# Will this change to a Trainium2 kernel pass its check?

The kernel runs 3 model parts in a row (beit, dsv2, gptneo) on the 8 cores of one Trainium2 chip. It is written with Tile and Bass and kept as a source tree under src/, which a build step joins into one file. The check builds it, runs it in the instruction-level simulator with the race detector on, and compares the outputs with a reference. The source before the change passes.

## The change

~~~diff
--- a/src/beit/loads.py
+++ b/src/beit/loads.py
@@ -15,8 +15,4 @@
     for name, row, key in (("bor", t.bor, "b_o"), ("lsr", t.lsr, "ls_a")):
         out["beit." + name] = (row[:], ins["beit_" + key][:].unsqueeze(0), row)
     return out
-def own_rows(t, ins, pid):
-    x = ins["beit_x"][bass.ds(pid * 64, 64), :]
-    for n in range(2):
-        yield t.xown[64 * n:64 * n + 64, :], x[:, 512 * n:512 * n + 512]
 
--- a/src/beit/out_proj.py
+++ b/src/beit/out_proj.py
@@ -1,15 +1,24 @@
+import concourse.bass as bass
 from concourse import mybir
 from src.beit.config import TILES
 from src.common.consts import first_column
 from src.common.norms import inv_root
 from src.common.order import NUMBER
-from src.common.pe import turn
+from src.common.pe import accumulate, turn
 from src.common.sems import RING
 ALU = mybir.AluOpType
 ACT = mybir.ActivationFunctionType
 def spread(nc, arena, c, bank, row, stop=True):
     for n in range(2):
         mm = nc.tensor.matmul(arena.banks[bank][64 * n:64 * n + 64, :], c.ones[0:1, 0:64], row[:, n * 512:(n + 1) * 512], start=True, stop=stop)
+    return mm
+def choose(nc, c, t, s, pid):
+    nc.vector.memset(t.sel[:], 0.0).then_inc(s.dve, 1)
+    nc.vector.wait_ge(s.dve, 1)
+    nc.vector.tensor_copy(t.sel[:, bass.ds(pid // 2, 1), :], c.eye[:, bass.ds(pid % 2 * 64, 64)].unsqueeze(1)).then_inc(s.dve, 1)
+def own_rows(nc, arena, t):
+    for n in range(2):
+        mm = accumulate(nc, arena.banks[5][64 * n:64 * n + 64, :], ((t.sel[:, i, :], t.x[:, i, n * 512:(n + 1) * 512]) for i in range(4)))
     return mm
 def vectors(nc, arena, c, t, s):
     bd, ls = first_column("beit_b_down"), first_column("beit_ls_m")
@@ -23,18 +32,17 @@
 def project(nc, arena, c, t, s):
     load = NUMBER["beit.wo"]
     nc.tensor.wait_ge(s.ring[load % RING], 16 * (load // RING + 1))
-    spread(nc, arena, c, 5, t.bor, stop=False)
+    spread(nc, arena, c, 4, t.bor, stop=False)
     for k in range(8):
         for n in range(2):
-            mm = nc.tensor.matmul(arena.banks[5][64 * n:64 * n + 64, :], t.mixr[:, k, :], t.wo[:, k, n * 512:(n + 1) * 512],
+            mm = nc.tensor.matmul(arena.banks[4][64 * n:64 * n + 64, :], t.mixr[:, k, :], t.wo[:, k, n * 512:(n + 1) * 512],
                                   start=False, stop=k == 7)
         if k in (0, 7):
             mm.then_inc(s.pe, 1)
-    nc.vector.wait_ge(s.rows, 64)
     nc.vector.wait_ge(s.pe, 2)
-    nc.vector.tensor_tensor(t.x1[:], arena.bank(5), t.lsa[:], ALU.mult).then_inc(s.dve, 1)
+    nc.vector.tensor_tensor(t.x1[:], arena.bank(4), t.lsa[:], ALU.mult).then_inc(s.dve, 1)
     nc.vector.wait_ge(s.dve, 1)
-    nc.vector.tensor_tensor(t.x1[:], t.x1[:], t.xown[:], ALU.add).then_inc(s.dve, 1)
+    nc.vector.tensor_tensor(t.x1[:], t.x1[:], arena.bank(5), ALU.add).then_inc(s.dve, 1)
     nc.vector.wait_ge(s.dve, 2)
     nc.vector.bn_stats(t.stats[:, 0, 0, :], t.x1[:]).then_inc(s.dve, 1)
     nc.vector.wait_ge(s.dve, 3)
--- a/src/beit/plan.py
+++ b/src/beit/plan.py
@@ -18,7 +18,6 @@
     "beit.p": ("act", 2048, [128, 3, 512], BF16),
     "beit.x1": ("down", 16384, [128, 512], F32),
     "beit.hn": ("down", 18432, [128, 512], BF16),
-    "beit.xown": ("up", 0, [128, 512], BF16),
     "beit.lsa": ("up", 1024, [128, 512], BF16),
     "beit.bor": ("up", 2048, [1, 1024], BF16),
     "beit.lsr": ("up", 4096, [1, 1024], BF16),
@@ -47,6 +46,7 @@
     "beit.yrow3": ("const", 7296, [128, 1024], BF16),
     "beit.sq": ("act", 6656, [128, 8, 64], BF16),
     "beit.rinv": ("act", 7680, [128, 64], F32),
+    "beit.sel": ("act", 7168, [128, 4, 64], BF16),
     "beit.stats": ("act", 13312, [128, 4, 2, 6], F32),
     "beit.aggr": ("act", 13504, [128, 4, 2], F32),
     "beit.small": ("act", 13568, [128, 64], F32),
--- a/src/beit/stages.py
+++ b/src/beit/stages.py
@@ -9,26 +9,31 @@
 def flat(x):
     return x[:].rearrange("p r k c -> p r (k c)")
 def start(k):
-    nc, t, d = k.nc, k.b, k.d
+    nc, c, s, t, d = k.nc, k.c, k.s, k.b, k.d
     nc.scalar.preload_act_table_set("natural_log_exp_and_others")
     done = {}
     with k.tc.tile_critical(name="loads_in", done=done):
-        at = k.load(done, "beit.x0", "beit.lsr")
-        pid = nc.sync.partition_id()
-        at = stream.rows(nc, k.s, done, (*loads.own_rows(t, k.ins, pid), *dsv2_loads.own_rows(d, k.ins, pid)), [t.xown, d.kcs], at)
-        at = k.load(done, "dsv2.wqr", "dsv2.wqr", at)
-        at = stream.rows(nc, k.s, done, dsv2_loads.own_tiles(d, k.ins, pid), [d.gown, d.wkvo], at)
-        k.load(done, "beit.wo", "dsv2.lift", at)
-    consts.build(nc, k.c)
-    with k.tc.tile_critical(name="pid", done={(k.s.pool, 1): [], (k.s.dve, 1): []}):
+        k.load(done, "beit.x0", "dsv2.grow")
+    with k.tc.tile_critical(name="pid", done={(s.pool, 1): [], (s.dve, 1): []}):
         k.pid, k.on_dve = nc.gpsimd.partition_id(), nc.vector.partition_id()
-        nc.gpsimd.nop().then_inc(k.s.pool, 1)
-        nc.vector.nop().then_inc(k.s.dve, 1)
+        nc.gpsimd.nop().then_inc(s.pool, 1)
+        nc.vector.nop().then_inc(s.dve, 1)
+    consts.build(nc, c)
+    done = {}
+    with k.tc.tile_critical(name="own", done=done):
+        out_proj.choose(nc, c, t, s, k.on_dve)
+        stream.own(nc, s, done, dsv2_loads.own_tiles(d, k.ins, k.pid), d.wkvo, "beit.x3")
+        done[(s.dve, 2)] = [t.sel[:], c.eye[:]]
 def vectors(k):
     arena, c, s, t, done = k.arena, k.c, k.s, k.b, {}
     with k.tc.tile_critical(name="beit_vec", done=done):
         at = out_proj.vectors(k.nc, arena, c, t, s)
         settle(done, s, at, [t.lsa, t.lsr, t.bls, c.cols_a, c.ones, arena.banks[3]])
+def own_rows(k):
+    t, done = k.b, {}
+    with k.tc.tile_critical(name="beit_own", done=done):
+        out_proj.own_rows(k.nc, k.arena, t).then_inc(k.s.pe, 1)
+        done[(k.s.pe, 1)] = [t.sel[:], t.x[:], k.arena.banks[5][:]]
 def attention(k):
     nc, tc, arena, c, s, t = k.nc, k.tc, k.arena, k.c, k.s, k.b
     done = {}
@@ -47,29 +52,30 @@
     land = [t.mixr, t.hall0, t.hall1, t.yall0, t.yall1, t.yall2, t.yall3, k.d.hT, k.d.rall, k.d.wkv]
     with tc.collective(replica_groups=EVERY, shared_outs=[x[:] for x in land], sems=13) as cc:
         scatter(cc, 0, t.mixr[:], t.mixT[:], "R p (S c) -> S p R c")
+        own_rows(k)
         dsv2.fold(k)
         gather(cc, 12, k.d.wkv[:], k.d.wkvs[:])
         vectors(k)
         done = {}
         with tc.tile_critical(name="beit_out", done=done):
             nc.sync.wait_ge(s.pe, 1)
-            k.load(done, "beit.wdn", "dsv2.wg0")
-            warm(nc, arena, c, 4, 8)
+            k.load(done, "beit.wdn", "dsv2.lift")
+            warm(nc, arena, c, 6, 8)
             at = out_proj.project(nc, arena, c, t, s)
-            warm(nc, arena, c, 4, 8)
+            warm(nc, arena, c, 6, 8)
             at = out_proj.norm(nc, arena, c, t, s, at)
             done[(s.act, at[1])] = [t.hs0[:]]
             done[(s.dve, at[2])] = [t.hs1[:]]
             at = out_proj.turn_residual(nc, arena, c, t, s, at)
-            settle(done, s, at, [t.mixr, t.wo, t.lsa, t.xown, t.bor, t.x1, t.stats, t.aggr, t.small, t.hn, t.x1bT, t.bls, c.eye, c.eye32, c.halves, c.ones,
-                                 c.cols_a, c.eps6, *[arena.banks[i] for i in (0, 2, 3, 4, 5, 7)]])
+            settle(done, s, at, [t.mixr, t.wo, t.lsa, t.bor, t.x1, t.stats, t.aggr, t.small, t.hn, t.x1bT, t.bls, c.eye, c.eye32, c.halves, c.ones,
+                                 c.cols_a, c.eps6, *[arena.banks[i] for i in (0, 2, 3, 4, 5, 6, 7)]])
         for p in range(2):
             gather(cc, 1 + p, flat((t.hall0, t.hall1)[p]), (t.hs0, t.hs1)[p][:].rearrange("p k c -> p (k c)"))
         dsv2.tables(k)
         done = {}
         with tc.tile_critical(name="beit_mlp", done=done):
             nc.sync.wait_ge(s.pe, 1)
-            k.load(done, "dsv2.wo", "dsv2.wg2")
+            k.load(done, "dsv2.wo", "dsv2.wg0")
             warm(nc, arena, c, 6, 12)
             at = mlp.up(nc, arena, c, t, s)
             done[(s.pe, at[0])] = [t.wup[:], t.hall0[:], t.hall1[:]]
--- a/src/common/order.py
+++ b/src/common/order.py
@@ -1,11 +1,10 @@
 ORDER = (
-    "beit.x0", "beit.x1", "beit.x2", "beit.x3", "beit.wq", "beit.wk", "beit.wv", "beit.hank0", "beit.hank1", "beit.bor", "beit.lsr",
-    "dsv2.wqr", "beit.wo", "beit.wup",
-    "dsv2.cos", "dsv2.sin", "dsv2.grow", "dsv2.lift",
-    "beit.wdn", "dsv2.wg0",
-    "dsv2.wo", "dsv2.wg2",
-    "gptneo.k0", "gptneo.k1", "dsv2.wu0", "dsv2.wu2",
-    "dsv2.wg1", "dsv2.wu1", "dsv2.sg1", "dsv2.su1", "dsv2.wd0", "dsv2.wd1", "dsv2.wd2", "dsv2.wd3",
+    "beit.x0", "beit.x1", "beit.x2", "beit.x3", "beit.wq", "beit.wk", "beit.wv", "beit.hank0", "beit.hank1", "dsv2.wqr", "beit.wo", "beit.wup",
+    "beit.bor", "beit.lsr", "dsv2.cos", "dsv2.sin", "dsv2.grow",
+    "beit.wdn", "dsv2.lift",
+    "dsv2.wo", "dsv2.wg0",
+    "gptneo.k0", "gptneo.k1", "dsv2.wu0",
+    "dsv2.wg2", "dsv2.wu2", "dsv2.wg1", "dsv2.wu1", "dsv2.sg1", "dsv2.su1", "dsv2.wd0", "dsv2.wd1", "dsv2.wd2", "dsv2.wd3",
     "gptneo.wq", "gptneo.wk", "gptneo.wv", "gptneo.v0", "gptneo.v1", "gptneo.wo",
 )
 NUMBER = {name: n for n, name in enumerate(ORDER)}
--- a/src/common/sems.py
+++ b/src/common/sems.py
@@ -2,7 +2,7 @@
 class Sems:
     def __init__(self, tc):
         self.pe, self.act, self.dve, self.pool, self.sp = (tc.alloc_semaphore(n) for n in ("pe", "act", "dve", "pool", "sp"))
-        self.rows = tc.alloc_semaphore("rows")
+        self.own = tc.alloc_semaphore("own")
         self.first = tc.alloc_semaphore("first")
         self.cols_a, self.cols_b = tc.alloc_semaphore("cols_a"), tc.alloc_semaphore("cols_b")
         self.ring = [tc.alloc_semaphore(f"ring{i}") for i in range(RING)]
--- a/src/common/stream.py
+++ b/src/common/stream.py
@@ -10,10 +10,10 @@
         nc.sync.nop().then_inc(s.sp, 1)
         done[(s.sp, at + i + 1)] = [tensor[:]]
     return at + len(numbers)
-def rows(nc, s, done, pairs, tensors, at):
+def own(nc, s, done, pairs, tensor, behind):
+    nc.gpsimd.wait_ge(s.ring[NUMBER[behind] % RING], 16 * (NUMBER[behind] // RING + 1))
     for dst, src in pairs:
-        nc.sync.dma_start(dst, src).then_inc(s.rows, 16)
-    nc.sync.nop().then_inc(s.sp, 1)
-    done[(s.sp, at + 1)] = [x[:] for x in tensors]
-    return at + 1
+        nc.gpsimd.dma_start(dst, src).then_inc(s.own, 16)
+    nc.gpsimd.nop().then_inc(s.pool, 1)
+    done[(s.pool, 1)] = [tensor[:]]
 
--- a/src/dsv2/loads.py
+++ b/src/dsv2/loads.py
@@ -20,13 +20,7 @@
         out["dsv2." + name] = (t.cst[:, n, :], ins["dsv2_" + name][:, :].rearrange("(p i) c -> p (i c)", i=3), t.cst)
     out["dsv2.grow"] = (t.grow[:], ins["dsv2_gates"][:, 0].unsqueeze(0), t.grow)
     return out
-def own_rows(t, ins, pid):
-    own = bass.ds((pid * 64 + 256) % 384, 64)
-    for q, name in ((0, "cos"), (3, "sin")):
-        yield t.kcs[:, q * 32:(q + 1) * 32], ins["dsv2_" + name][own, :]
 def own_tiles(t, ins, pid):
     for n in range(2):
-        rows = bass.ds(pid * 128 + 1024 * n, 128)
-        yield t.gown[:, n:n + 1], ins["dsv2_g_a"][rows].unsqueeze(1)
-        yield t.wkvo[:, n, :], ins["dsv2_w_kv"][rows, :]
+        yield t.wkvo[:, n, :], ins["dsv2_w_kv"][bass.ds(pid * 128 + 1024 * n, 128), :]
 
--- a/src/dsv2/plan.py
+++ b/src/dsv2/plan.py
@@ -12,12 +12,13 @@
     "dsv2.wd": ("down", 0, [128, 7, 2048], BF16),
     "dsv2.diag": ("act", 2048, [128, 16, 128], BF16),
     "dsv2.down": ("act", 6144, [128, 2, 128], BF16),
-    "dsv2.gown": ("const", 9984, [128, 2], BF16),
-    "dsv2.gownf": ("const", 10016, [128, 2], F32),
+    "dsv2.gown": ("const", 9984, [128, 2], F32),
     "dsv2.qtab": ("const", 3200, [128, 384], F32),
     "dsv2.cs": ("const", 4736, [128, 3, 128], BF16),
     "dsv2.kcs": ("const", 5504, [64, 128], BF16),
-    "dsv2.cst": ("const", 7936, [128, 2, 96], BF16),
+    "dsv2.cst": ("const", 7296, [128, 2, 96], BF16),
+    "dsv2.tab": ("const", 7680, [128, 384], BF16),
+    "dsv2.town": ("const", 8448, [128, 64], BF16),
     "dsv2.grow": ("const", 8960, [1, 384], BF16),
     "dsv2.gates": ("const", 5760, [128, 2, 384], BF16),
     "dsv2.lsrc": ("const", 7296, [128, 5, 64], BF16),
--- a/src/dsv2/stages.py
+++ b/src/dsv2/stages.py
@@ -15,7 +15,7 @@
         done = {}
         with tc.tile_critical(name="dsv2_entry", done=done):
             nc.sync.wait_ge(s.pe, 3)
-            k.load(done, "gptneo.k0", "dsv2.wu2")
+            k.load(done, "gptneo.k0", "dsv2.wu0")
             at = latents.norm(nc, arena, c, t, s)
             query.piece(nc, arena, t, 0)
             query.piece(nc, arena, t, 1)
@@ -61,7 +61,7 @@
     done = {}
     with tc.tile_critical(name="dsv2_up", done=done):
         nc.sync.wait_ge(s.pe, 1)
-        k.load(done, "dsv2.wg1", "gptneo.wo")
+        k.load(done, "dsv2.wg2", "gptneo.wo")
         warm(nc, arena, c, 7, 8)
         at = hidden.up(nc, arena, c, t, s)
         settle(done, s, at, [t.xg0, t.xg1, t.wg, t.wu, t.ssall, t.rst, t.rstg, t.gates, t.t1, t.t2, t.sil, t.hid, c.ones, c.eye, c.ones32,
--- a/src/dsv2/start.py
+++ b/src/dsv2/start.py
@@ -3,8 +3,8 @@
 def fold(k):
     s, t, done = k.s, k.d, {}
     with k.tc.tile_critical(name="dsv2_fold", done=done):
-        at = weights.fold_own(k.nc, k.arena, k.c, t, s, (0, 0, 0, 0))
-        settle(done, s, at, [t.gown, t.gownf, t.down, t.wkvo, t.wkvs, k.c.eye, k.arena.banks[3], k.arena.banks[7]])
+        at = weights.fold_own(k.nc, k.arena, k.c, t, s, k.on_dve, (0, 0, 0, 0))
+        settle(done, s, at, [t.gown, t.down, t.wkvo, t.wkvs, k.c.eye, k.c.cols_b, k.arena.banks[3], k.arena.banks[7]])
     done = {}
     with k.tc.tile_critical(name="dsv2_fold_q", done=done):
         at = weights.fold_query(k.nc, k.arena, k.c, t, s)
@@ -12,8 +12,8 @@
 def tables(k):
     s, t, done = k.s, k.d, {}
     with k.tc.tile_critical(name="dsv2_tables", done=done):
-        at = weights.tables(k.nc, k.arena, k.c, t, s, config.SCALE)
-        settle(done, s, at, [t.cs, t.cst, t.kcs, t.grow, t.gates, t.qtab, k.c.eye, k.c.ones, k.arena.banks[1], k.arena.banks[7]])
+        at = weights.tables(k.nc, k.arena, k.c, t, s, config.SCALE, k.on_dve)
+        settle(done, s, at, [t.cs, t.cst, t.kcs, t.tab, t.town, t.grow, t.gates, t.qtab, k.c.eye, k.c.ones, k.arena.banks[1], k.arena.banks[7]])
 def landing(k):
     return [k.d.hT[:, p, :, :, :] for p in range(4)]
 
--- a/src/dsv2/weights.py
+++ b/src/dsv2/weights.py
@@ -1,3 +1,4 @@
+import concourse.bass as bass
 from concourse import mybir
 from src.common.consts import first_column
 from src.common.order import NUMBER
@@ -30,15 +31,16 @@
     nc.vector.tensor_copy(w[:, :, :, 192:224], w[:, :, :, 160:192])
     nc.vector.tensor_copy(w[:, :, :, 224:256], w[:, :, :, 128:160]).then_inc(s.dve, 1)
     return 8, 4, 13, 0
-def fold_own(nc, arena, c, t, s, at):
+def fold_own(nc, arena, c, t, s, pid, at):
     pe, act, dve, pool = at
-    nc.vector.wait_ge(s.rows, 128)
-    nc.vector.tensor_copy(t.gownf[:], t.gown[:]).then_inc(s.dve, 1)
+    g = first_column("dsv2_g_a")
+    gains = c.cols_b[:, g:g + 16].rearrange("p (n k) -> p n k", n=2)
+    nc.vector.tensor_copy(t.gown[:].unsqueeze(2), gains[:, :, bass.ds(pid, 1)]).then_inc(s.dve, 1)
     nc.vector.wait_ge(s.dve, dve + 1)
     for n in range(2):
-        last = nc.vector.tensor_scalar(t.down[:, n, :], c.eye[:], t.gownf[:, n:n + 1], None, ALU.mult)
+        last = nc.vector.tensor_scalar(t.down[:, n, :], c.eye[:], t.gown[:, n:n + 1], None, ALU.mult)
     last.then_inc(s.dve, 1)
-    nc.tensor.wait_ge(s.rows, 128)
+    nc.tensor.wait_ge(s.own, 32)
     nc.tensor.wait_ge(s.dve, dve + 2)
     for bank, cols in ((7, slice(0, 512)), (3, slice(512, 576))):
         out = arena.bank(bank, cols.stop - cols.start)
@@ -48,7 +50,7 @@
     nc.vector.wait_ge(s.pe, pe + 2)
     empty(nc, s, False, t.wkvs[:, 512:576], arena.bank(3, 64))
     return pe + 2, act + 1, dve + 3, pool
-def tables(nc, arena, c, t, s, scale):
+def tables(nc, arena, c, t, s, scale, pid):
     for name, engine in (("grow", nc.tensor), ("cos", nc.vector), ("sin", nc.vector)):
         load = NUMBER["dsv2." + name]
         engine.wait_ge(s.ring[load % RING], 16 * (load // RING + 1))
@@ -58,9 +60,6 @@
     nc.vector.tensor_copy(t.cs[:, :, 0:64].rearrange("p i (d c) -> p i d c", d=2), cos.unsqueeze(2).broadcast_to([128, 3, 2, 32]))
     nc.vector.tensor_copy(t.cs[:, :, 96:128], sin)
     nc.vector.tensor_scalar(t.cs[:, :, 64:96], sin, -1.0, None, ALU.mult).then_inc(s.dve, 1)
-    nc.vector.wait_ge(s.rows, 64)
-    nc.vector.tensor_copy(t.kcs[:, 32:64], t.kcs[:, 0:32])
-    nc.vector.tensor_scalar(t.kcs[:, 64:96], t.kcs[:, 96:128], -1.0, None, ALU.mult)
     nc.vector.memset(t.gates[64:128, 1, :], 1.0)
     out = arena.bank16(7)
     nc.tensor.wait_ge(s.dve, 1)
@@ -69,7 +68,14 @@
     nc.vector.tensor_copy(t.gates[:, 0, :], gates)
     nc.vector.tensor_copy(t.gates[0:64, 1, :], gates[0:64, :])
     nc.vector.wait_ge(s.pe, 2)
-    nc.vector.tensor_scalar(t.qtab[:].rearrange("c (p i) -> c i p", i=3), out[:, 0:384].rearrange("c (i p) -> c i p", i=3),
-                            scale, None, ALU.mult).then_inc(s.dve, 1)
-    return 2, 0, 2, 0
+    nc.vector.tensor_copy(t.tab[:].rearrange("c (p i) -> c i p", i=3), out[:, 0:384].rearrange("c (i p) -> c i p", i=3)).then_inc(s.dve, 1)
+    nc.vector.wait_ge(s.dve, 2)
+    nc.vector.tensor_copy(t.town[:], t.tab[:, bass.ds((pid * 64 + 256) % 384, 64)]).then_inc(s.dve, 1)
+    nc.tensor.wait_ge(s.dve, 3)
+    own = arena.bank16(7)[0:64, 384:512]
+    nc.tensor.transpose(own, t.town[:], c.eye[:]).then_inc(s.pe, 1)
+    nc.vector.tensor_scalar(t.qtab[:], t.tab[:], scale, None, ALU.mult)
+    nc.vector.wait_ge(s.pe, 3)
+    nc.vector.tensor_copy(t.kcs[:], own).then_inc(s.dve, 1)
+    return 3, 0, 4, 0
 
~~~

## Review

Nothing has been read yet beyond the change itself. The first lines wanted are those of src/beit/stages.py before the change: which tile_critical blocks surround loads_in, pid, attention and the collective, and what does each settle?

~~~text
$ cat -n src/beit/stages.py | sed -n '1,80p'
1	from src.beit import attention as mix
2	from src.beit import finish, loads, mlp, norm_in, out_proj, qkv
3	from src.common import consts, stream
4	from src.common.exchange import EVERY, gather, scatter
5	from src.common.sems import settle
6	from src.common.warm import warm
7	from src.dsv2 import loads as dsv2_loads
8	from src.dsv2 import start as dsv2
9	def flat(x):
10	    return x[:].rearrange("p r k c -> p r (k c)")
11	def start(k):
12	    nc, t, d = k.nc, k.b, k.d
13	    nc.scalar.preload_act_table_set("natural_log_exp_and_others")
14	    done = {}
15	    with k.tc.tile_critical(name="loads_in", done=done):
16	        at = k.load(done, "beit.x0", "beit.lsr")
17	        pid = nc.sync.partition_id()
18	        at = stream.rows(nc, k.s, done, (*loads.own_rows(t, k.ins, pid), *dsv2_loads.own_rows(d, k.ins, pid)), [t.xown, d.kcs], at)
19	        at = k.load(done, "dsv2.wqr", "dsv2.wqr", at)
20	        at = stream.rows(nc, k.s, done, dsv2_loads.own_tiles(d, k.ins, pid), [d.gown, d.wkvo], at)
21	        k.load(done, "beit.wo", "dsv2.lift", at)
22	    consts.build(nc, k.c)
23	    with k.tc.tile_critical(name="pid", done={(k.s.pool, 1): [], (k.s.dve, 1): []}):
24	        k.pid, k.on_dve = nc.gpsimd.partition_id(), nc.vector.partition_id()
25	        nc.gpsimd.nop().then_inc(k.s.pool, 1)
26	        nc.vector.nop().then_inc(k.s.dve, 1)
27	def vectors(k):
28	    arena, c, s, t, done = k.arena, k.c, k.s, k.b, {}
29	    with k.tc.tile_critical(name="beit_vec", done=done):
30	        at = out_proj.vectors(k.nc, arena, c, t, s)
31	        settle(done, s, at, [t.lsa, t.lsr, t.bls, c.cols_a, c.ones, arena.banks[3]])
32	def attention(k):
33	    nc, tc, arena, c, s, t = k.nc, k.tc, k.arena, k.c, k.s, k.b
34	    done = {}
35	    with tc.tile_critical(name="beit_in", done=done):
36	        warm(nc, arena, c, 5, 12)
37	        consts.load_first(nc, c, s, k.ins)
38	        consts.load_columns(nc, c, s, k.ins)
39	        at = norm_in.run(nc, arena, c, t, s)
40	        done.update({(s.dve, at[2] + 1): [c.cols_a[:]], (s.dve, at[2] + 3): [c.cols_b[:]]})
41	        at = qkv.run(nc, arena, c, t, s, at)
42	        at = mix.run(nc, arena, c, t, s, at)
43	        settle(done, s, at, [t.x, t.h, t.hT, t.stats, t.aggr, t.small, t.wq, t.wk, t.wv, t.qT, t.kT, t.v, t.p, t.pt, t.mixT, t.hank,
44	                             t.gb, c.eye, c.flip, c.ones, c.first, c.rows_a, c.rows_b, c.eps6, *arena.banks])
45	def feed_forward(k):
46	    nc, tc, arena, c, s, t = k.nc, k.tc, k.arena, k.c, k.s, k.b
47	    land = [t.mixr, t.hall0, t.hall1, t.yall0, t.yall1, t.yall2, t.yall3, k.d.hT, k.d.rall, k.d.wkv]
48	    with tc.collective(replica_groups=EVERY, shared_outs=[x[:] for x in land], sems=13) as cc:
49	        scatter(cc, 0, t.mixr[:], t.mixT[:], "R p (S c) -> S p R c")
50	        dsv2.fold(k)
51	        gather(cc, 12, k.d.wkv[:], k.d.wkvs[:])
52	        vectors(k)
53	        done = {}
54	        with tc.tile_critical(name="beit_out", done=done):
55	            nc.sync.wait_ge(s.pe, 1)
56	            k.load(done, "beit.wdn", "dsv2.wg0")
57	            warm(nc, arena, c, 4, 8)
58	            at = out_proj.project(nc, arena, c, t, s)
59	            warm(nc, arena, c, 4, 8)
60	            at = out_proj.norm(nc, arena, c, t, s, at)
61	            done[(s.act, at[1])] = [t.hs0[:]]
62	            done[(s.dve, at[2])] = [t.hs1[:]]
63	            at = out_proj.turn_residual(nc, arena, c, t, s, at)
64	            settle(done, s, at, [t.mixr, t.wo, t.lsa, t.xown, t.bor, t.x1, t.stats, t.aggr, t.small, t.hn, t.x1bT, t.bls, c.eye, c.eye32, c.halves, c.ones,
65	                                 c.cols_a, c.eps6, *[arena.banks[i] for i in (0, 2, 3, 4, 5, 7)]])
66	        for p in range(2):
67	            gather(cc, 1 + p, flat((t.hall0, t.hall1)[p]), (t.hs0, t.hs1)[p][:].rearrange("p k c -> p (k c)"))
68	        dsv2.tables(k)
69	        done = {}
70	        with tc.tile_critical(name="beit_mlp", done=done):
71	            nc.sync.wait_ge(s.pe, 1)
72	            k.load(done, "dsv2.wo", "dsv2.wg2")
73	            warm(nc, arena, c, 6, 12)
74	            at = mlp.up(nc, arena, c, t, s)
75	            done[(s.pe, at[0])] = [t.wup[:], t.hall0[:], t.hall1[:]]
76	            at = mlp.down(nc, arena, t, s, at)
77	            for p, y in enumerate((t.ysrc0, t.ysrc1, t.ysrc2, t.ysrc3)):
78	                done.setdefault((s.act, at[1] - 6 + 2 * p), []).append(y[:])
79	            settle(done, s, at, [t.wdn, t.hid, c.cols_a, c.ones, c.eye, *arena.banks])
80	        for p in range(4):
~~~

The lines show loads_in, consts.build, pid, beit_in, then fold, vectors and beit_out; attention settles arena.banks as a whole. The changed start adds block own, and sel lies at act 7168. Hazards: sel against sq or other act tiles, bank 5, t.x lifetime, const bytes of tab and town, ring order. Which tiles of src/beit/plan.py share those bytes?

~~~text
$ cat -n src/beit/plan.py | sed -n '1,75p'
1	from src.common.arena import BF16, F32
2	TABLE = {
3	    "beit.wq": ("early", 0, [128, 8, 128], BF16),
4	    "beit.wk": ("early", 2048, [128, 8, 128], BF16),
5	    "beit.wv": ("early", 4096, [128, 8, 128], BF16),
6	    "beit.wo": ("early", 6144, [128, 8, 1024], BF16),
7	    "beit.wup": ("early", 22528, [128, 8, 512], BF16),
8	    "beit.wdn": ("early", 30720, [128, 4, 1024], BF16),
9	    "beit.hank": ("early", 38912, [128, 2, 896], BF16),
10	    "beit.x": ("down", 0, [128, 4, 1024], BF16),
11	    "beit.h": ("down", 8192, [128, 4, 1024], BF16),
12	    "beit.hT": ("down", 16384, [128, 8, 512], BF16),
13	    "beit.qT": ("down", 24576, [128, 512], BF16),
14	    "beit.kT": ("down", 25600, [128, 512], BF16),
15	    "beit.v": ("down", 26624, [128, 4, 128], BF16),
16	    "beit.mixT": ("down", 27648, [128, 512], BF16),
17	    "beit.pt": ("down", 8192, [128, 2, 4, 512], BF16),
18	    "beit.p": ("act", 2048, [128, 3, 512], BF16),
19	    "beit.x1": ("down", 16384, [128, 512], F32),
20	    "beit.hn": ("down", 18432, [128, 512], BF16),
21	    "beit.xown": ("up", 0, [128, 512], BF16),
22	    "beit.lsa": ("up", 1024, [128, 512], BF16),
23	    "beit.bor": ("up", 2048, [1, 1024], BF16),
24	    "beit.lsr": ("up", 4096, [1, 1024], BF16),
25	    "beit.hs0": ("act", 8192, [128, 4, 64], BF16),
26	    "beit.hs1": ("act", 8704, [128, 4, 64], BF16),
27	    "beit.x1bT": ("act", 9216, [128, 8, 64], F32),
28	    "beit.hall0": ("up", 10240, [128, 8, 4, 64], BF16),
29	    "beit.hall1": ("up", 14336, [128, 8, 4, 64], BF16),
30	    "beit.yall0": ("up", 18432, [128, 8, 2, 64], BF16),
31	    "beit.yall1": ("up", 20480, [128, 8, 2, 64], BF16),
32	    "beit.yall2": ("up", 22528, [128, 8, 2, 64], BF16),
33	    "beit.yall3": ("up", 24576, [128, 8, 2, 64], BF16),
34	    "beit.mixr": ("up", 26624, [128, 8, 64], BF16),
35	    "beit.ysrc0": ("down", 8192, [128, 8, 2, 64], BF16),
36	    "beit.ysrc1": ("down", 10240, [128, 8, 2, 64], BF16),
37	    "beit.ysrc2": ("down", 12288, [128, 8, 2, 64], BF16),
38	    "beit.ysrc3": ("down", 14336, [128, 8, 2, 64], BF16),
39	    "beit.hid": ("down", 24576, [128, 4, 512], BF16),
40	    "beit.y0p0": ("act", 8192, [128, 2, 64], BF16),
41	    "beit.y0p1": ("act", 8448, [128, 2, 64], BF16),
42	    "beit.y0p2": ("act", 8704, [128, 2, 64], BF16),
43	    "beit.y0p3": ("act", 8960, [128, 2, 64], BF16),
44	    "beit.yrow0": ("act", 8448, [128, 1024], BF16),
45	    "beit.yrow1": ("act", 10496, [128, 1024], BF16),
46	    "beit.yrow2": ("raw", 27648, [128, 1024], BF16),
47	    "beit.yrow3": ("const", 7296, [128, 1024], BF16),
48	    "beit.sq": ("act", 6656, [128, 8, 64], BF16),
49	    "beit.rinv": ("act", 7680, [128, 64], F32),
50	    "beit.stats": ("act", 13312, [128, 4, 2, 6], F32),
51	    "beit.aggr": ("act", 13504, [128, 4, 2], F32),
52	    "beit.small": ("act", 13568, [128, 64], F32),
53	    "beit.gb": ("act", 13856, [128, 2, 8], F32),
54	    "beit.bls": ("act", 13824, [128, 8], F32),
55	}
~~~

Inside this table sel at act 7168 to 7680 meets sq at act 6656 to 7680, while p ends at 5120; sq's user is still unread, as are tiles of the other plans. Which dsv2 tiles lie at act 7168 to 7680 and at const 7296 to 8576?

~~~text
$ cat -n src/dsv2/plan.py | sed -n '1,80p'
1	from src.common.arena import BF16, F32
2	TABLE = {
3	    "dsv2.wqr": ("raw", 0, [128, 16, 384], BF16),
4	    "dsv2.wkv": ("raw", 12288, [128, 8, 576], BF16),
5	    "dsv2.wkvo": ("raw", 21504, [128, 2, 576], BF16),
6	    "dsv2.wkvs": ("raw", 23808, [128, 576], BF16),
7	    "dsv2.wqc": ("attn", 0, [128, 8, 512], BF16),
8	    "dsv2.lift": ("attn", 17408, [128, 4, 512], BF16),
9	    "dsv2.wo": ("attn", 21504, [128, 16, 256], BF16),
10	    "dsv2.wg": ("gate", 0, [128, 16, 880], BF16),
11	    "dsv2.wu": ("up", 0, [128, 16, 880], BF16),
12	    "dsv2.wd": ("down", 0, [128, 7, 2048], BF16),
13	    "dsv2.diag": ("act", 2048, [128, 16, 128], BF16),
14	    "dsv2.down": ("act", 6144, [128, 2, 128], BF16),
15	    "dsv2.gown": ("const", 9984, [128, 2], BF16),
16	    "dsv2.gownf": ("const", 10016, [128, 2], F32),
17	    "dsv2.qtab": ("const", 3200, [128, 384], F32),
18	    "dsv2.cs": ("const", 4736, [128, 3, 128], BF16),
19	    "dsv2.kcs": ("const", 5504, [64, 128], BF16),
20	    "dsv2.cst": ("const", 7936, [128, 2, 96], BF16),
21	    "dsv2.grow": ("const", 8960, [1, 384], BF16),
22	    "dsv2.gates": ("const", 5760, [128, 2, 384], BF16),
23	    "dsv2.lsrc": ("const", 7296, [128, 5, 64], BF16),
24	    "dsv2.latn": ("const", 7936, [64, 512], BF16),
25	    "dsv2.krot": ("const", 8960, [64, 2, 64], BF16),
26	    "dsv2.ktmp": ("const", 9216, [64, 2, 64], F32),
27	    "dsv2.small": ("const", 9728, [128, 64], F32),
28	    "dsv2.hT": ("attn", 8192, [128, 4, 8, 2, 64], BF16),
29	    "dsv2.rall": ("act", 0, [1, 8, 64], F32),
30	    "dsv2.rq": ("act", 2048, [128, 384], F32),
31	    "dsv2.lat": ("early", 8192, [128, 8, 5, 64], BF16),
32	    "dsv2.mix0": ("early", 13312, [128, 8, 384], BF16),
33	    "dsv2.mix1": ("early", 19456, [128, 8, 384], BF16),
34	    "dsv2.resid": ("early", 25600, [128, 6, 2, 64], BF16),
35	    "dsv2.qn": ("early", 27648, [128, 2, 384], BF16),
36	    "dsv2.qr": ("early", 29184, [128, 2, 384], BF16),
37	    "dsv2.kn": ("early", 30720, [128, 2, 384], BF16),
38	    "dsv2.v": ("early", 32256, [128, 3, 256], BF16),
39	    "dsv2.pt": ("early", 33792, [128, 2, 3, 384], BF16),
40	    "dsv2.p": ("early", 38400, [128, 3, 384], BF16),
41	    "dsv2.latv": ("act", 2048, [128, 4, 384], BF16),
42	    "dsv2.mixs0": ("act", 5120, [128, 384], BF16),
43	    "dsv2.mixs1": ("act", 5888, [128, 384], BF16),
44	    "dsv2.x2T": ("raw", 24576, [128, 2, 384], F32),
45	    "dsv2.residg": ("act", 6656, [128, 2, 384], BF16),
46	    "dsv2.xgs0": ("early", 35328, [128, 192], BF16),
47	    "dsv2.xgs1": ("early", 35712, [128, 192], BF16),
48	    "dsv2.xgs2": ("early", 36096, [128, 384], BF16),
49	    "dsv2.sq": ("early", 36864, [128, 2, 384], BF16),
50	    "dsv2.ssrow": ("early", 38400, [1, 384], F32),
51	    "dsv2.x2n": ("act", 5376, [128, 3, 256], F32),
52	    "dsv2.xg0": ("early", 0, [128, 8, 384], BF16),
53	    "dsv2.xg1": ("early", 6144, [128, 8, 384], BF16),
54	    "dsv2.ssall": ("early", 40960, [8, 384], F32),
55	    "dsv2.rst": ("early", 27648, [128, 384], F32),
56	    "dsv2.rstg": ("early", 29184, [128, 2, 384], F32),
57	    "dsv2.t1": ("early", 32256, [128, 2, 384], F32),
58	    "dsv2.t2": ("early", 35328, [128, 2, 384], F32),
59	    "dsv2.sil": ("early", 38400, [128, 2, 384], BF16),
60	    "dsv2.hid": ("act", 0, [128, 7, 384], BF16),
61	    "dsv2.ysrc0": ("early", 13312, [128, 2048], BF16),
62	    "dsv2.ysrc1": ("early", 17408, [128, 2048], BF16),
63	    "dsv2.ysrc2": ("early", 21504, [128, 2048], BF16),
64	    "dsv2.yall0": ("gate", 0, [128, 8, 256], BF16),
65	    "dsv2.yall1": ("gate", 4096, [128, 8, 256], BF16),
66	    "dsv2.y16all": ("gate", 12288, [128, 8, 256], BF16),
67	    "dsv2.y1all0": ("up", 0, [128, 8, 256], BF16),
68	    "dsv2.y1all1": ("up", 4096, [128, 8, 256], BF16),
69	    "dsv2.y1all2": ("up", 8192, [128, 8, 256], BF16),
70	    "dsv2.four": ("up", 12288, [128, 4, 256], F32),
71	    "dsv2.y16s": ("gate", 22016, [128, 16, 16], BF16),
72	    "dsv2.y1n0": ("gate", 25088, [128, 256], BF16),
73	    "dsv2.y1n1": ("gate", 25600, [128, 256], BF16),
74	    "dsv2.y1n2": ("gate", 26112, [128, 256], BF16),
75	}
~~~

The tiles of every other file are still open. Which other entries stand in act and const, how does the arena hand out tiles, and where are the constant tiles placed?

~~~text
$ grep -rnE '\("(act|const)", [0-9]+|class |def |alloc_|release|\.psum|banks' src/common
src/common/warm.py:1:def warm(nc, arena, c, bank, n):
src/common/arena.py:16:class Arena:
src/common/arena.py:17:    def __init__(self, nc):
src/common/arena.py:19:        slab = nc.alloc_sbuf_tensor("arena", [P, END - BASE - 64], mybir.dt.uint8)
src/common/arena.py:21:        self.banks = [nc.alloc_psum_tensor(f"bank{i}", [P, 512], F32) for i in range(8)]
src/common/arena.py:22:    def place(self, name, region, at, shape, dtype=BF16):
src/common/arena.py:28:        return self.nc.alloc_sbuf_tensor_at(name, list(shape), dtype, offset=BASE + first + at)
src/common/arena.py:29:    def bank(self, i, cols=512, rows=P):
src/common/arena.py:30:        return self.banks[i][0:rows, 0:cols]
src/common/arena.py:31:    def bank16(self, i):
src/common/arena.py:32:        return self.banks[i][:, :].bitcast(BF16)
src/common/arena.py:33:class Names:
src/common/arena.py:34:    def __init__(self, arena, table):
src/common/stream.py:3:def issue(nc, s, loads, done, first, last, at=0):
src/common/stream.py:13:def rows(nc, s, done, pairs, tensors, at):
src/common/counts.py:1:class Counts:
src/common/counts.py:3:    def __init__(self, s):
src/common/counts.py:6:    def mark(self, engine, inst):
src/common/counts.py:10:    def last(self):
src/common/counts.py:12:def finish(done, mark, *tensors):
src/common/consts.py:6:    "const.eye": ("const", 0, [P, P], BF16),
src/common/consts.py:7:    "const.flip": ("const", 256, [P, P], BF16),
src/common/consts.py:8:    "const.ones": ("const", 512, [P, P], BF16),
src/common/consts.py:9:    "const.mask": ("const", 768, [P, P], BF16),
src/common/consts.py:10:    "const.eye32": ("const", 1024, [P, P], F32),
src/common/consts.py:11:    "const.ones32": ("const", 1536, [P, P], F32),
src/common/consts.py:12:    "const.halves": ("const", 10240, [P, P], F32),
src/common/consts.py:13:    "const.rows_a": ("const", 2048, [P, P], BF16),
src/common/consts.py:14:    "const.rows_b": ("const", 2304, [P, P], BF16),
src/common/consts.py:15:    "const.cols_a": ("const", 2560, [P, 64], F32),
src/common/consts.py:16:    "const.cols_b": ("const", 2816, [P, 64], F32),
src/common/consts.py:17:    "const.first": ("const", 3136, [P, 2, 8], BF16),
src/common/consts.py:18:    "const.eps6": ("const", 3072, [P, 1], F32),
src/common/consts.py:19:    "const.eps5": ("const", 3104, [P, 1], F32),
src/common/consts.py:26:def first_column(name):
src/common/consts.py:34:def build(nc, c):
src/common/consts.py:48:def load_columns(nc, c, s, ins):
src/common/consts.py:54:def load_first(nc, c, s, ins):
src/common/consts.py:57:def turn_columns(nc, arena, c, s, group, bank):
src/common/consts.py:62:def keep_columns(nc, arena, c, s, group, bank):
(59 lines in all)
~~~

At act 7168 to 7680 the dsv2 table shows residg (6656 to 8192) and x2n (5376 to 8448), while down ends at 6656 and diag at 6144; const 7296 to 8576 is shared by lsrc and latn. The grep shows place adding a region offset. How far apart are the regions?

~~~text
$ cat -n src/common/arena.py | sed -n '1,50p'
1	from concourse import mybir
2	BF16, F32 = mybir.dt.bfloat16, mybir.dt.float32
3	P = 128
4	BASE, END = 16640, 229344
5	REGIONS = {
6	    "const": (0, 10752),
7	    "gate": (10752, 28160),
8	    "up": (38912, 28160),
9	    "down": (67072, 28672),
10	    "attn": (95744, 29696),
11	    "raw": (125440, 30720),
12	    "early": (156160, 42496),
13	    "act": (198656, 13984),
14	}
15	assert all(a + n <= END - BASE for a, n in REGIONS.values())
16	class Arena:
17	    def __init__(self, nc):
18	        self.nc = nc
19	        slab = nc.alloc_sbuf_tensor("arena", [P, END - BASE - 64], mybir.dt.uint8)
20	        assert slab is not None
21	        self.banks = [nc.alloc_psum_tensor(f"bank{i}", [P, 512], F32) for i in range(8)]
22	    def place(self, name, region, at, shape, dtype=BF16):
23	        first, room = REGIONS[region]
24	        size = (2 if dtype == BF16 else 4)
25	        for n in shape[1:]:
26	            size *= n
27	        assert at % 32 == 0 and at + size <= room, f"{name}: {at} + {size} bytes in {region} of {room}"
28	        return self.nc.alloc_sbuf_tensor_at(name, list(shape), dtype, offset=BASE + first + at)
29	    def bank(self, i, cols=512, rows=P):
30	        return self.banks[i][0:rows, 0:cols]
31	    def bank16(self, i):
32	        return self.banks[i][:, :].bitcast(BF16)
33	class Names:
34	    def __init__(self, arena, table):
35	        for name, (region, at, shape, dtype) in table.items():
36	            setattr(self, name.split(".")[1], arena.place(name, region, at, shape, dtype))
~~~

What do issue, accumulate, settle, load, load_columns and the ring size look like, and which code moves the partition of beit_x into tiles?

~~~text
$ grep -rnE . src/common/stream.py
1:from src.common.order import NUMBER, ORDER
2:from src.common.sems import RING
3:def issue(nc, s, loads, done, first, last, at=0):
4:    numbers = range(NUMBER[first], NUMBER[last] + 1)
5:    for i, n in enumerate(numbers):
6:        dst, src, tensor = loads[ORDER[n]]
7:        if n >= RING:
8:            nc.sync.wait_ge(s.ring[n % RING], 16 * (n // RING))
9:        nc.sync.dma_start(dst, src).then_inc(s.ring[n % RING], 16)
10:        nc.sync.nop().then_inc(s.sp, 1)
11:        done[(s.sp, at + i + 1)] = [tensor[:]]
12:    return at + len(numbers)
13:def rows(nc, s, done, pairs, tensors, at):
14:    for dst, src in pairs:
15:        nc.sync.dma_start(dst, src).then_inc(s.rows, 16)
16:    nc.sync.nop().then_inc(s.sp, 1)
17:    done[(s.sp, at + 1)] = [x[:] for x in tensors]
18:    return at + 1
~~~

The whole weights file of dsv2 decides the changed tables and fold_own. Which banks, semaphore counts and waits do fold_query, fold_own and tables use before the change?

~~~text
$ cat -n src/dsv2/weights.py | sed -n '1,78p'
1	from concourse import mybir
2	from src.common.consts import first_column
3	from src.common.order import NUMBER
4	from src.common.pe import accumulate, empty, turn
5	from src.common.sems import RING
6	ALU = mybir.AluOpType
7	def diagonals(nc, c, t, s):
8	    g = first_column("dsv2_g_a")
9	    for k in range(8):
10	        for j in (k, 8 + k):
11	            d = nc.vector.tensor_scalar(t.diag[:, j, :], c.eye[:], c.cols_b[:, g + j:g + j + 1], None, ALU.mult)
12	        d.then_inc(s.dve, 1)
13	    return 0, 0, 8, 0
14	def fold_query(nc, arena, c, t, s):
15	    load = NUMBER["dsv2.wqr"]
16	    nc.tensor.wait_ge(s.ring[load % RING], 16 * (load // RING + 1))
17	    diagonals(nc, c, t, s)
18	    for k in range(8):
19	        out = arena.bank((0, 2, 1, 6)[k % 4], 384)
20	        if k >= 4:
21	            nc.tensor.wait_ge((s.act, s.dve)[k % 2], k // 2 - 1 + 8 * (k % 2))
22	        nc.tensor.wait_ge(s.dve, k + 1)
23	        nc.tensor.matmul(out, t.diag[:, k, :], t.wqr[:, k, :], start=True, stop=False)
24	        nc.tensor.matmul(out, t.diag[:, 8 + k, :], t.wqr[:, 8 + k, :], start=False, stop=True).then_inc(s.pe, 1)
25	        (nc.scalar, nc.vector)[k % 2].wait_ge(s.pe, k + 1)
26	        empty(nc, s, k % 2 == 0, t.wqc[:, k, :].rearrange("p (h c) -> p h c", h=2)[:, :, 0:192], out.rearrange("p (h c) -> p h c", h=2))
27	    w = t.wqc[:, :, :].rearrange("p k (h c) -> p k h c", h=2)
28	    nc.vector.wait_ge(s.act, 4)
29	    nc.vector.wait_ge(s.dve, 12)
30	    nc.vector.tensor_copy(w[:, :, :, 192:224], w[:, :, :, 160:192])
31	    nc.vector.tensor_copy(w[:, :, :, 224:256], w[:, :, :, 128:160]).then_inc(s.dve, 1)
32	    return 8, 4, 13, 0
33	def fold_own(nc, arena, c, t, s, at):
34	    pe, act, dve, pool = at
35	    nc.vector.wait_ge(s.rows, 128)
36	    nc.vector.tensor_copy(t.gownf[:], t.gown[:]).then_inc(s.dve, 1)
37	    nc.vector.wait_ge(s.dve, dve + 1)
38	    for n in range(2):
39	        last = nc.vector.tensor_scalar(t.down[:, n, :], c.eye[:], t.gownf[:, n:n + 1], None, ALU.mult)
40	    last.then_inc(s.dve, 1)
41	    nc.tensor.wait_ge(s.rows, 128)
42	    nc.tensor.wait_ge(s.dve, dve + 2)
43	    for bank, cols in ((7, slice(0, 512)), (3, slice(512, 576))):
44	        out = arena.bank(bank, cols.stop - cols.start)
45	        accumulate(nc, out, ((t.down[:, n, :], t.wkvo[:, n, cols]) for n in range(2))).then_inc(s.pe, 1)
46	    nc.scalar.wait_ge(s.pe, pe + 1)
47	    empty(nc, s, True, t.wkvs[:, 0:512], arena.bank(7))
48	    nc.vector.wait_ge(s.pe, pe + 2)
49	    empty(nc, s, False, t.wkvs[:, 512:576], arena.bank(3, 64))
50	    return pe + 2, act + 1, dve + 3, pool
51	def tables(nc, arena, c, t, s, scale):
52	    for name, engine in (("grow", nc.tensor), ("cos", nc.vector), ("sin", nc.vector)):
53	        load = NUMBER["dsv2." + name]
54	        engine.wait_ge(s.ring[load % RING], 16 * (load // RING + 1))
55	    gates = arena.bank(1, 384)
56	    nc.tensor.matmul(gates, c.ones[0:1, :], t.grow[:], start=True, stop=True).then_inc(s.pe, 1)
57	    cos, sin = (t.cst[:, n, :].rearrange("p (i c) -> p i c", i=3) for n in range(2))
58	    nc.vector.tensor_copy(t.cs[:, :, 0:64].rearrange("p i (d c) -> p i d c", d=2), cos.unsqueeze(2).broadcast_to([128, 3, 2, 32]))
59	    nc.vector.tensor_copy(t.cs[:, :, 96:128], sin)
60	    nc.vector.tensor_scalar(t.cs[:, :, 64:96], sin, -1.0, None, ALU.mult).then_inc(s.dve, 1)
61	    nc.vector.wait_ge(s.rows, 64)
62	    nc.vector.tensor_copy(t.kcs[:, 32:64], t.kcs[:, 0:32])
63	    nc.vector.tensor_scalar(t.kcs[:, 64:96], t.kcs[:, 96:128], -1.0, None, ALU.mult)
64	    nc.vector.memset(t.gates[64:128, 1, :], 1.0)
65	    out = arena.bank16(7)
66	    nc.tensor.wait_ge(s.dve, 1)
67	    turn(nc, out, (t.cs[:, i, :] for i in range(3)), c.eye).then_inc(s.pe, 1)
68	    nc.vector.wait_ge(s.pe, 1)
69	    nc.vector.tensor_copy(t.gates[:, 0, :], gates)
70	    nc.vector.tensor_copy(t.gates[0:64, 1, :], gates[0:64, :])
71	    nc.vector.wait_ge(s.pe, 2)
72	    nc.vector.tensor_scalar(t.qtab[:].rearrange("c (p i) -> c i p", i=3), out[:, 0:384].rearrange("c (i p) -> c i p", i=3),
73	                            scale, None, ALU.mult).then_inc(s.dve, 1)
74	    return 2, 0, 2, 0
~~~

The constants file places cols_b and builds eye. Does cols_b hold sixteen columns of dsv2_g_a, who writes them, and on which engine is eye built?

~~~text
$ cat -n src/common/consts.py | sed -n '1,80p'
1	from concourse import mybir
2	from src.common.arena import BF16, F32, P
3	ALU = mybir.AluOpType
4	MASKED = -(2.0 ** 100)
5	TABLE = {
6	    "const.eye": ("const", 0, [P, P], BF16),
7	    "const.flip": ("const", 256, [P, P], BF16),
8	    "const.ones": ("const", 512, [P, P], BF16),
9	    "const.mask": ("const", 768, [P, P], BF16),
10	    "const.eye32": ("const", 1024, [P, P], F32),
11	    "const.ones32": ("const", 1536, [P, P], F32),
12	    "const.halves": ("const", 10240, [P, P], F32),
13	    "const.rows_a": ("const", 2048, [P, P], BF16),
14	    "const.rows_b": ("const", 2304, [P, P], BF16),
15	    "const.cols_a": ("const", 2560, [P, 64], F32),
16	    "const.cols_b": ("const", 2816, [P, 64], F32),
17	    "const.first": ("const", 3136, [P, 2, 8], BF16),
18	    "const.eps6": ("const", 3072, [P, 1], F32),
19	    "const.eps5": ("const", 3104, [P, 1], F32),
20	}
21	COLUMNS = {
22	    "a": [("beit_b_q", 1), ("beit_b_k", 1), ("beit_b_v", 1), ("beit_g_m", 8),
23	          ("beit_b_m", 8), ("beit_b_up", 4), ("beit_b_down", 8), ("beit_ls_m", 8), ("gptneo_b_o", 16)],
24	    "b": [("dsv2_g_a", 16), ("dsv2_g_c", 4), ("dsv2_g_m", 2), ("gptneo_g_a", 16), ("gptneo_b_a", 16)],
25	}
26	def first_column(name):
27	    for group in COLUMNS.values():
28	        at = 0
29	        for key, n in group:
30	            if key == name:
31	                return at
32	            at += n
33	    raise KeyError(name)
34	def build(nc, c):
35	    g = nc.gpsimd
36	    g.memset(c.ones[:], 1.0)
37	    g.memset(c.ones32[:], 1.0)
38	    g.affine_select(c.eye[:], c.ones[:], [[-1, P]], ALU.is_equal, 0.0, base=0, channel_multiplier=1)
39	    g.affine_select(c.flip[:], c.ones[:], [[1, P]], ALU.is_equal, 0.0, base=1 - P, channel_multiplier=1)
40	    g.affine_select(c.eye32[:], c.ones32[:], [[-1, P]], ALU.is_equal, 0.0, base=0, channel_multiplier=1)
41	    g.memset(c.halves[:], 0.0)
42	    for at in (-64, 0, 64):
43	        g.affine_select(c.halves[:], c.halves[:], [[-1, P]], ALU.not_equal, 0.5, base=at, channel_multiplier=1)
44	    g.memset(c.eps6[:], 1e-6)
45	    g.memset(c.eps5[:], 1e-5)
46	    g.memset(c.mask[:], 0.0)
47	    g.affine_select(c.mask[:], c.mask[:], [[-1, P]], ALU.is_ge, MASKED, base=0, channel_multiplier=1)
48	def load_columns(nc, c, s, ins):
49	    for group, rows, sem in (("a", c.rows_a, s.cols_a), ("b", c.rows_b, s.cols_b)):
50	        at = 0
51	        for key, n in COLUMNS[group]:
52	            nc.scalar.dma_start(rows[at:at + n, :], ins[key][:].rearrange("(k p) -> k p", p=P)).then_inc(sem, 16)
53	            at += n
54	def load_first(nc, c, s, ins):
55	    for n, key in enumerate(("beit_g_a", "beit_b_a")):
56	        nc.scalar.dma_start(c.first[:, n, :], ins[key][:].rearrange("(p k) -> p k", k=8)).then_inc(s.first, 16)
57	def turn_columns(nc, arena, c, s, group, bank):
58	    n = sum(n for _, n in COLUMNS[group])
59	    rows, sem = (c.rows_a, s.cols_a) if group == "a" else (c.rows_b, s.cols_b)
60	    nc.tensor.wait_ge(sem, 16 * len(COLUMNS[group]))
61	    nc.tensor.transpose(arena.bank16(bank)[:, 0:n], rows[0:n, :], c.eye[0:n, 0:n]).then_inc(s.pe, 1)
62	def keep_columns(nc, arena, c, s, group, bank):
63	    n = sum(n for _, n in COLUMNS[group])
64	    cols = c.cols_a if group == "a" else c.cols_b
65	    nc.vector.tensor_copy(cols[:, 0:n], arena.bank16(bank)[:, 0:n]).then_inc(s.dve, 1)
~~~

Regions do not overlap, cols_b holds sixteen dsv2_g_a columns, and issue waits for load n minus RING before load n. Old project waited for beit.wo before reading bor; the change puts bor and lsr behind wo, a new hazard. What is RING, and which waits name which loads?

~~~text
$ grep -rnE 'NUMBER\[|RING =|on_dve|k\.pid|own_rows|NUMBER\b.*for|load\(done|\.load\b|ring\[|"(beit|dsv2)\.(bor|lsr|lift|wqr|wo)"|sq\[' src
src/gptneo/norm.py:24:    return of_hg, h.mark("dve", nc.vector.tensor_tensor(t.sq[:], t.cen[:], t.cen[:], ALU.mult))
src/gptneo/attention.py:28:    for load in (NUMBER["gptneo.v0"], NUMBER["gptneo.v1"]):
src/gptneo/attention.py:29:        nc.tensor.wait_ge(s.ring[load % RING], 16 * (load // RING + 1))
src/gptneo/weights.py:6:    load = NUMBER[f"gptneo.k{h}"]
src/gptneo/weights.py:7:    nc.tensor.wait_ge(s.ring[load % RING], 16 * (load // RING + 1))
src/gptneo/out_proj.py:11:    load = NUMBER["gptneo.wo"]
src/gptneo/out_proj.py:12:    nc.tensor.wait_ge(s.ring[load % RING], 16 * (load // RING + 1))
src/gptneo/qkv.py:9:    w, load = getattr(t, name), NUMBER["gptneo." + name]
src/gptneo/qkv.py:10:    nc.tensor.wait_ge(s.ring[load % RING], 16 * (load // RING + 1))
src/common/stream.py:4:    numbers = range(NUMBER[first], NUMBER[last] + 1)
src/common/stream.py:8:            nc.sync.wait_ge(s.ring[n % RING], 16 * (n // RING))
src/common/stream.py:9:        nc.sync.dma_start(dst, src).then_inc(s.ring[n % RING], 16)
src/common/order.py:2:    "beit.x0", "beit.x1", "beit.x2", "beit.x3", "beit.wq", "beit.wk", "beit.wv", "beit.hank0", "beit.hank1", "beit.bor", "beit.lsr",
src/common/order.py:3:    "dsv2.wqr", "beit.wo", "beit.wup",
src/common/order.py:4:    "dsv2.cos", "dsv2.sin", "dsv2.grow", "dsv2.lift",
src/common/order.py:6:    "dsv2.wo", "dsv2.wg2",
src/common/order.py:11:NUMBER = {name: n for n, name in enumerate(ORDER)}
src/common/sems.py:1:RING = 24
src/common/softmax.py:21:            sb, pn, k = arena.bank(ring[(n + 1) % len(ring)], widths[n + 1]), p[:, (n + 1) % 3, 0:widths[n + 1]], 4 * n + 4
src/beit/stages.py:16:        at = k.load(done, "beit.x0", "beit.lsr")
src/beit/stages.py:18:        at = stream.rows(nc, k.s, done, (*loads.own_rows(t, k.ins, pid), *dsv2_loads.own_rows(d, k.ins, pid)), [t.xown, d.kcs], at)
src/beit/stages.py:19:        at = k.load(done, "dsv2.wqr", "dsv2.wqr", at)
src/beit/stages.py:21:        k.load(done, "beit.wo", "dsv2.lift", at)
src/beit/stages.py:24:        k.pid, k.on_dve = nc.gpsimd.partition_id(), nc.vector.partition_id()
src/beit/stages.py:56:            k.load(done, "beit.wdn", "dsv2.wg0")
src/beit/stages.py:72:            k.load(done, "dsv2.wo", "dsv2.wg2")
src/beit/norm_in.py:11:    load, var, rstd = NUMBER[f"beit.x{i}"], t.aggr[:, i, 1:2], t.small[:, i:i + 1]
src/beit/norm_in.py:12:    nc.vector.wait_ge(s.ring[load % RING], 16 * (load // RING + 1))
src/beit/mlp.py:10:    load = NUMBER["beit.wup"]
src/beit/mlp.py:11:    nc.tensor.wait_ge(s.ring[load % RING], 16 * (load // RING + 1))
src/beit/mlp.py:27:    load = NUMBER["beit.wdn"]
src/beit/mlp.py:28:    nc.tensor.wait_ge(s.ring[load % RING], 16 * (load // RING + 1))
src/beit/plan.py:6:    "beit.wo": ("early", 6144, [128, 8, 1024], BF16),
src/beit/plan.py:23:    "beit.bor": ("up", 2048, [1, 1024], BF16),
src/beit/plan.py:24:    "beit.lsr": ("up", 4096, [1, 1024], BF16),
src/beit/finish.py:21:    nc.vector.tensor_tensor(t.sq[:, ks, :], own[:], own[:], ALU.mult).then_inc(s.dve, 1)
src/beit/finish.py:25:        row = nc.tensor.matmul(arena.bank(6, 64), c.ones[:], t.sq[:, k, :], start=k == 0, stop=k == 7)
src/beit/finish.py:26:        col = nc.tensor.matmul(arena.bank(7, 1, rows=64), t.sq[:, k, :], c.ones[:, 0:1], start=k == 0, stop=k == 7)
src/beit/attention.py:12:    for n in (NUMBER["beit.hank0"], NUMBER["beit.hank1"]):
src/beit/attention.py:13:        nc.tensor.wait_ge(s.ring[n % RING], 16 * (n // RING + 1))
(74 lines in all)
~~~

Out_proj itself has to show how the old code waited for bor and lsr. Which waits stand before spread in vectors and project, and which banks do norm and turn_residual use?

~~~text
$ cat -n src/beit/out_proj.py | sed -n '8,85p'
8	ALU = mybir.AluOpType
9	ACT = mybir.ActivationFunctionType
10	def spread(nc, arena, c, bank, row, stop=True):
11	    for n in range(2):
12	        mm = nc.tensor.matmul(arena.banks[bank][64 * n:64 * n + 64, :], c.ones[0:1, 0:64], row[:, n * 512:(n + 1) * 512], start=True, stop=stop)
13	    return mm
14	def vectors(nc, arena, c, t, s):
15	    bd, ls = first_column("beit_b_down"), first_column("beit_ls_m")
16	    for load in (NUMBER["beit.bor"], NUMBER["beit.lsr"]):
17	        nc.tensor.wait_ge(s.ring[load % RING], 16 * (load // RING + 1))
18	    spread(nc, arena, c, 3, t.lsr).then_inc(s.pe, 1)
19	    nc.vector.tensor_tensor(t.bls[:], c.cols_a[:, bd:bd + 8], c.cols_a[:, ls:ls + 8], ALU.mult).then_inc(s.dve, 1)
20	    nc.scalar.wait_ge(s.pe, 1)
21	    nc.scalar.copy(t.lsa[:], arena.bank(3)).then_inc(s.act, 1)
22	    return 1, 1, 1, 0
23	def project(nc, arena, c, t, s):
24	    load = NUMBER["beit.wo"]
25	    nc.tensor.wait_ge(s.ring[load % RING], 16 * (load // RING + 1))
26	    spread(nc, arena, c, 5, t.bor, stop=False)
27	    for k in range(8):
28	        for n in range(2):
29	            mm = nc.tensor.matmul(arena.banks[5][64 * n:64 * n + 64, :], t.mixr[:, k, :], t.wo[:, k, n * 512:(n + 1) * 512],
30	                                  start=False, stop=k == 7)
31	        if k in (0, 7):
32	            mm.then_inc(s.pe, 1)
33	    nc.vector.wait_ge(s.rows, 64)
34	    nc.vector.wait_ge(s.pe, 2)
35	    nc.vector.tensor_tensor(t.x1[:], arena.bank(5), t.lsa[:], ALU.mult).then_inc(s.dve, 1)
36	    nc.vector.wait_ge(s.dve, 1)
37	    nc.vector.tensor_tensor(t.x1[:], t.x1[:], t.xown[:], ALU.add).then_inc(s.dve, 1)
38	    nc.vector.wait_ge(s.dve, 2)
39	    nc.vector.bn_stats(t.stats[:, 0, 0, :], t.x1[:]).then_inc(s.dve, 1)
40	    nc.vector.wait_ge(s.dve, 3)
41	    nc.vector.bn_aggr(t.aggr[:, 0, :], t.stats[:, 0, 0, :]).then_inc(s.dve, 1)
42	    return 2, 0, 4, 0
43	def norm(nc, arena, c, t, s, at):
44	    pe, act, dve, pool = at
45	    g, b = first_column("beit_g_m"), first_column("beit_b_m")
46	    both, gap, var = arena.bank(2, 2), t.small[:, 0:1], t.small[:, 1:2]
47	    nc.tensor.wait_ge(s.dve, dve)
48	    nc.tensor.matmul(both, c.halves[:], t.aggr[:, 0, :], start=True, stop=True).then_inc(s.pe, 1)
49	    nc.vector.wait_ge(s.pe, pe + 1)
50	    nc.vector.tensor_tensor(gap, t.aggr[:, 0, 0:1], both[:, 0:1], ALU.subtract).then_inc(s.dve, 1)
51	    nc.vector.wait_ge(s.dve, dve + 1)
52	    nc.vector.scalar_tensor_tensor(var, gap, gap, both[:, 1:2], ALU.mult, ALU.add).then_inc(s.dve, 1)
53	    nc.scalar.wait_ge(s.dve, dve + 2)
54	    inv_root(nc, s, act, var, var, c.eps6[:])
55	    nc.vector.wait_ge(s.act, act + 2)
56	    nc.vector.tensor_scalar(t.hn[:], t.x1[:], both[:, 0:1], var, ALU.subtract, ALU.mult).then_inc(s.dve, 1)
57	    nc.tensor.wait_ge(s.dve, dve + 3)
58	    for p in range(2):
59	        turn(nc, arena.bank16((7, 3)[p]), (t.hn[:, k * 128:(k + 1) * 128] for k in (2 * p, 2 * p + 1)), c.eye).then_inc(s.pe, 1)
60	    for p, hs in enumerate((t.hs0, t.hs1)):
61	        tp = arena.bank16((7, 3)[p])
62	        (nc.scalar, nc.vector)[p].wait_ge(s.pe, pe + 2 + p)
63	        for i, j in enumerate(TILES[p]):
64	            n, k = j // 4, j % 4
65	            src = tp[:, k % 2 * 128 + n * 64:k % 2 * 128 + n * 64 + 64]
66	            gain, bias = c.cols_a[:, g + j:g + j + 1], c.cols_a[:, b + j:b + j + 1]
67	            if p:
68	                last = nc.vector.tensor_scalar(hs[:, i, :], src, gain, bias, ALU.mult, ALU.add)
69	            else:
70	                last = nc.scalar.activation(hs[:, i, :], src, ACT.Identity, bias=bias, scale=gain)
71	        last.then_inc((s.act, s.dve)[p], 1)
72	    return pe + 3, act + 3, dve + 4, pool
73	def turn_residual(nc, arena, c, t, s, at):
74	    pe, act, dve, pool = at
75	    xt = arena.bank(0)
76	    turn(nc, xt, (t.x1[:, k * 128:(k + 1) * 128] for k in range(4)), c.eye32).then_inc(s.pe, 1)
77	    nc.vector.wait_ge(s.pe, pe + 1)
78	    nc.vector.tensor_tensor(t.x1bT[:].rearrange("p (n k) t -> p k n t", n=2), xt.rearrange("p (k n t) -> p k n t", k=4, n=2),
79	                            t.bls[:].rearrange("p (n k) -> p k n", n=2).unsqueeze(3).broadcast_to([128, 4, 2, 64]), ALU.add).then_inc(s.dve, 1)
80	    return pe + 1, act, dve + 1, pool
~~~

RING is 24; vectors waits on tensor for bor and lsr before project, so that hazard closes if vectors keeps its order. The sq user is finish. Open: layout and overwriting of t.x, accumulate, lift's reader, waits for wg and wu, dynamic slices with on_dve. Which lines show these?

~~~text
$ grep -rnE 't\.x\[|beit\.x|beit_x|lift|def accumulate|start=n|enumerate\(pairs|k\.(pid|on_dve)|bass\.ds|f"dsv2\.|\(t\.x|s\.rows|for load in|\.wg[0-9]' src
src/gptneo/norm.py:15:    return h.mark("dve", nc.vector.tensor_copy(t.xT[:], x.rearrange("p (k t) -> p k t", k=16)))
src/gptneo/attention.py:28:    for load in (NUMBER["gptneo.v0"], NUMBER["gptneo.v1"]):
src/gptneo/out_proj.py:20:    return h.mark("dve", nc.vector.tensor_tensor(by_tile(t.xb), t.xT[:], c.cols_a[:, b:b + 16].unsqueeze(2).broadcast_to([128, 16, 16]), ALU.add))
src/common/stream.py:15:        nc.sync.dma_start(dst, src).then_inc(s.rows, 16)
src/common/order.py:2:    "beit.x0", "beit.x1", "beit.x2", "beit.x3", "beit.wq", "beit.wk", "beit.wv", "beit.hank0", "beit.hank1", "beit.bor", "beit.lsr",
src/common/order.py:4:    "dsv2.cos", "dsv2.sin", "dsv2.grow", "dsv2.lift",
src/common/order.py:5:    "beit.wdn", "dsv2.wg0",
src/common/order.py:6:    "dsv2.wo", "dsv2.wg2",
src/common/order.py:8:    "dsv2.wg1", "dsv2.wu1", "dsv2.sg1", "dsv2.su1", "dsv2.wd0", "dsv2.wd1", "dsv2.wd2", "dsv2.wd3",
src/common/pe.py:1:def accumulate(nc, out, terms):
src/beit/stages.py:16:        at = k.load(done, "beit.x0", "beit.lsr")
src/beit/stages.py:21:        k.load(done, "beit.wo", "dsv2.lift", at)
src/beit/stages.py:24:        k.pid, k.on_dve = nc.gpsimd.partition_id(), nc.vector.partition_id()
src/beit/stages.py:56:            k.load(done, "beit.wdn", "dsv2.wg0")
src/beit/stages.py:72:            k.load(done, "dsv2.wo", "dsv2.wg2")
src/beit/norm_in.py:11:    load, var, rstd = NUMBER[f"beit.x{i}"], t.aggr[:, i, 1:2], t.small[:, i:i + 1]
src/beit/norm_in.py:13:    nc.vector.bn_stats(t.stats[:, i, 0, :], t.x[:, i, 0:512])
src/beit/norm_in.py:14:    nc.vector.bn_stats(t.stats[:, i, 1, :], t.x[:, i, 512:1024]).then_inc(s.dve, 1)
src/beit/norm_in.py:21:    nc.vector.tensor_scalar(t.h[:, i, :], t.x[:, i, :], t.aggr[:, i, 0:1], t.small[:, i:i + 1],
src/beit/plan.py:10:    "beit.x": ("down", 0, [128, 4, 1024], BF16),
src/beit/plan.py:19:    "beit.x1": ("down", 16384, [128, 512], F32),
src/beit/plan.py:21:    "beit.xown": ("up", 0, [128, 512], BF16),
src/beit/plan.py:27:    "beit.x1bT": ("act", 9216, [128, 8, 64], F32),
src/beit/out_proj.py:16:    for load in (NUMBER["beit.bor"], NUMBER["beit.lsr"]):
src/beit/out_proj.py:33:    nc.vector.wait_ge(s.rows, 64)
src/beit/out_proj.py:35:    nc.vector.tensor_tensor(t.x1[:], arena.bank(5), t.lsa[:], ALU.mult).then_inc(s.dve, 1)
src/beit/out_proj.py:37:    nc.vector.tensor_tensor(t.x1[:], t.x1[:], t.xown[:], ALU.add).then_inc(s.dve, 1)
src/beit/out_proj.py:76:    turn(nc, xt, (t.x1[:, k * 128:(k + 1) * 128] for k in range(4)), c.eye32).then_inc(s.pe, 1)
src/beit/out_proj.py:78:    nc.vector.tensor_tensor(t.x1bT[:].rearrange("p (n k) t -> p k n t", n=2), xt.rearrange("p (k n t) -> p k n t", k=4, n=2),
src/beit/loads.py:9:    out = {f"beit.x{i}": (t.x[:, i, :], ins["beit_x"][i * 128:(i + 1) * 128, :], t.x) for i in range(4)}
src/beit/loads.py:19:    x = ins["beit_x"][bass.ds(pid * 64, 64), :]
src/dsv2/stages.py:10:from src.dsv2 import down as out_sums, experts as hidden, finish as total, latents, lift, out_proj, query
src/dsv2/stages.py:34:            at = lift.run(nc, arena, c, t, s, k.on_dve)
src/dsv2/stages.py:37:            settle(done, s, at, [t.lat, t.latv, t.lift, t.kn, t.v, t.qn, t.qr, t.p, t.pt, t.small, t.mixs1, t.hT, t.resid, t.residg,
src/dsv2/stages.py:45:    with tc.collective(replica_groups=EVERY, shared_outs=[x[:] for x in (t.xg0, t.xg1, t.ssall)], sems=4) as cc:
src/dsv2/stages.py:54:            gather(cc, i, t.xg0[:, :, tokens], (t.xgs0, t.xgs1)[i][:])
src/dsv2/stages.py:64:        k.load(done, "dsv2.wg1", "gptneo.wo")
src/dsv2/stages.py:80:        at = out_sums.last_tokens(nc, arena, t, s, k.pid)
src/dsv2/down.py:19:    own = t.y16s[:, bass.ds(pid * 2, 2), :]
src/dsv2/experts.py:14:        mm = nc.tensor.matmul(arena.bank(bank, 384, rows=n)[:, tokens], w[:, 2 * r + m, j * 128:j * 128 + n], (t.xg0, t.xg1)[m][:, r, tokens],
(57 lines in all)
~~~

beit_x rows lie as tile i times 128 plus partition, which matches choose; norm_in reads t.x without writing it in the listed lines. lift.run is called in dsv2/stages.py. wg2 and wu2 now load only after the sync wait for s.pe 1 in dsv2_up. Does hidden.up raise s.pe before it waits for wg2 or wu2?

~~~text
$ cat -n src/dsv2/experts.py | sed -n '1,65p'
1	from concourse import mybir
2	from src.common.norms import inv_root
3	from src.common.order import NUMBER
4	from src.common.sems import RING
5	from src.dsv2.config import HALVES, HID_TILES
6	ALU = mybir.AluOpType
7	ACT = mybir.ActivationFunctionType
8	def half(nc, arena, t, s, w, name, bank, j, m, tokens=slice(0, 384)):
9	    n = HID_TILES[j]
10	    for part in {0: (f"w{name}0",), 2: (f"w{name}2",), 3: (f"w{name}1",), 5: (f"s{name}1",)}.get(j, ()) if m == 0 else ():
11	        load = NUMBER["dsv2." + part]
12	        nc.tensor.wait_ge(s.ring[load % RING], 16 * (load // RING + 1))
13	    for r in range(8):
14	        mm = nc.tensor.matmul(arena.bank(bank, 384, rows=n)[:, tokens], w[:, 2 * r + m, j * 128:j * 128 + n], (t.xg0, t.xg1)[m][:, r, tokens],
15	                              start=m == 0 and r == 0 and tokens.start == 0, stop=m == 1 and r == 7)
16	    return mm
17	def inverse_root(nc, arena, c, t, s):
18	    ss = arena.bank(4, 384)
19	    nc.tensor.matmul(ss, c.ones32[0:8, :], t.ssall[:], start=True, stop=True).then_inc(s.pe, 1)
20	    nc.scalar.wait_ge(s.pe, 3)
21	    inv_root(nc, s, 0, t.rst[:], ss, c.eps6[:], 1.0 / 2048)
22	    nc.vector.wait_ge(s.act, 2)
23	    for i in range(2):
24	        nc.vector.tensor_tensor(t.rstg[:, i, :], t.rst[:], t.gates[:, i, :], ALU.mult).then_inc(s.dve, 1)
25	def up(nc, arena, c, t, s):
26	    for tokens in HALVES:
27	        for j in range(2):
28	            half(nc, arena, t, s, t.wg, "g", j, j, 0, tokens)
29	            half(nc, arena, t, s, t.wu, "u", 2 + j, j, 0, tokens)
30	    for j, n in enumerate(HID_TILES):
31	        b = j % 2
32	        if j >= 2:
33	            nc.tensor.wait_ge(s.dve, 3 * (j - 2) + 3)
34	            half(nc, arena, t, s, t.wg, "g", b, j, 0)
35	        half(nc, arena, t, s, t.wg, "g", b, j, 1).then_inc(s.pe, 1)
36	        if j >= 2:
37	            nc.tensor.wait_ge(s.dve, 3 * (j - 2) + 4)
38	            half(nc, arena, t, s, t.wu, "u", 2 + b, j, 0)
39	        half(nc, arena, t, s, t.wu, "u", 2 + b, j, 1).then_inc(s.pe, 1)
40	        if j == 0:
41	            inverse_root(nc, arena, c, t, s)
42	        of_gate, of_up = (1, 2) if j == 0 else (2 * j + 2, 2 * j + 3)
43	        t1, t2, sil = t.t1[0:n, b, :], t.t2[0:n, b, :], t.sil[0:n, b, :]
44	        scale = t.rst[0:n, :] if j == 6 else t.rstg[0:n, 1 if j == 5 else 0, :]
45	        nc.vector.wait_ge(s.pe, of_gate)
46	        if j == 0:
47	            nc.vector.wait_ge(s.dve, 2)
48	        nc.vector.tensor_tensor(t1, arena.bank(b, 384, rows=n), t.rst[0:n, :], ALU.mult).then_inc(s.dve, 1)
49	        nc.scalar.wait_ge(s.dve, 3 * j + 3)
50	        nc.scalar.activation(sil, t1, ACT.Silu).then_inc(s.act, 1)
51	        nc.vector.wait_ge(s.pe, of_up)
52	        nc.vector.tensor_tensor(t2, arena.bank(2 + b, 384, rows=n), scale, ALU.mult).then_inc(s.dve, 1)
53	        nc.vector.wait_ge(s.act, j + 3)
54	        nc.vector.wait_ge(s.dve, 3 * j + 4)
55	        nc.vector.tensor_tensor(t.hid[0:n, j, :], t2, sil, ALU.mult).then_inc(s.dve, 1)
56	    return 15, 9, 23, 0
~~~

Lines 10 to 41 of experts.py answer the last question: half m=1 for j=0 raises s.pe before wg2 or wu2 is first waited for at j=2, so the sync wait opens. Still open are Tile's handling of criticals and the range of dynamic slices on vector. Does the changed kernel pass?

## Verdict

1. The change replaces the DMA loads of xown, kcs and gown by on-chip selection: choose and own_rows into bank 5, a slice of cols_b, and town transposed in tables. wkvo moves to gpsimd.
2. Memory: regions are disjoint (arena.py 5-14). sel (act 7168-7680) meets sq of beit, used in finish.py, and residg and x2n of dsv2, likely later; down ends at 6656. cst, tab and town end at const 7680, 8448 and 8576, before grow at 8960; lsrc, latn and yrow3 share these bytes, likely later.
3. Banks: fold_query uses 0, 2, 1, 6, fold_own 7 and 3, vectors 3, norm 2, 7, 3, turn_residual 0. Bank 5 keeps the rows while project uses 4 and warm uses 6.
4. Loads: bor and lsr now follow wo, but vectors waits for both on tensor (out_proj.py 16-17) before project. RING is 24 and issue waits for the slot's earlier load.
5. The heaviest risk is a deadlock in dsv2_up, where wg2 and wu2 load behind s.pe 1. experts.py raises s.pe at j=0 and waits for those parts at j=2, so it does not block.
6. Values: x rows are i*128+p (loads.py 9), matching sel; g_a columns n*8+pid match the old rows; the table layout and its scaling match.
7. Open: Tile's handling of s.dve and s.pool between pid and own, whether it orders the reads of t.x, and the bounds of the dynamic slices. These are likely sound, as no line read contradicts them.

Forecast: passes.

## The check

~~~text
tile_stack_beit_dsv2_gptneo.py: 47 modules, 1749 lines
Relative error of output 0 in the simulator: 3.510e-03
Relative error of output 1 in the simulator: 5.940e-03
Relative error of output 2 in the simulator: 6.601e-03
1 passed
~~~

## What the pass rests on

The result shows a pass with relative errors up to 6.601e-03; it leaves step 7 of the trace, on Tile's handling, unexplained. In the change the pool nop after the triggers marks wkvo done, and the tensor wait on s.own covers the arrival. Is that wait what orders the matmuls after the two DMA writes?

stream.own raises s.pool by a nop that follows the two DMA triggers on gpsimd, so done frees wkvo at the trigger and not at the arrival. Each DMA adds 16 to s.own, and fold_own makes tensor wait for 2 times 16 = 32 before its matmuls read wkvo. Without this wait, no line that was read orders the DMA writes before these reads. The kernel should then fail in the race detector with a RaceCondition on wkvo, although the bytes have likely arrived by then.

~~~diff
--- a/src/dsv2/weights.py
+++ b/src/dsv2/weights.py
@@ -40,7 +40,6 @@
     for n in range(2):
         last = nc.vector.tensor_scalar(t.down[:, n, :], c.eye[:], t.gown[:, n:n + 1], None, ALU.mult)
     last.then_inc(s.dve, 1)
-    nc.tensor.wait_ge(s.own, 32)
     nc.tensor.wait_ge(s.dve, dve + 2)
     for bank, cols in ((7, slice(0, 512)), (3, slice(512, 576))):
         out = arena.bank(bank, cols.stop - cols.start)
~~~

Data race: the build succeeds, and the race detector likely reports a RaceCondition between a gpsimd DMA write of wkvo and a tensor matmul read of wkvo in the dsv2_fold block.

~~~text
tile_stack_beit_dsv2_gptneo.py: 47 modules, 1748 lines
E   concourse.bass_interp.WorkerRaceCondition: Worker process crashed during simulation: 1 (exit code 1), 2 (exit code 1), 3 (exit code 1), 4 (exit code 1), 5 (exit code 1), 6 (exit code 1), 7 (exit code 1), 8 (exit code 1)
E   Worker 1 raised bass_rust.RaceCondition: Single-core race (core 0)
E   READ(timed_kernel/dsv2.wkvo_162) without proper synchronization with prior op WRITE(timed_kernel/dsv2.wkvo_162) that updates own to 16, but this READ only waited on own >= 0. The prior op is SDMA packets on SWDGE queue 0 (qPoolDynamic) engines 0,1,2,3,4,5,6,7,8,9,10,11,12,13,14,15 (#0 on engine 0).
E   Prior Instruction I-351 :  PL DMACopy out=[dt.bfloat16@timed_kernel/dsv2.wkvo_162_set:[[1152, 128], [1, 576]], R64[Pool_bcreg0_lo:Pool_bcreg0_hi]] in=[dt.bfloat16@dsv2_w_kv_set:R[Pool_tmp_3702][[576, 128], [1, 576]], R64[Pool_bcreg0_lo:Pool_bcreg0_hi]] queue=qPoolDynamic mode=Copy oob_is_err=True cce_op=AluOpType.bypass single_packet=False ant_dge_precooked=False  update:S[own]+=16 layer=timed_kernel
E   Current Instruction I-763 :  PE Matmult wait:S[pool]>=2 out=[dt.float32@bank7_set:[[512, 128], [1, 512]]] in=[dt.bfloat16@timed_kernel/dsv2.wkvo_162_set:[[1152, 128], [1, 512]], dt.bfloat16@timed_kernel/dsv2.down_171_set:[[256, 128], [1, 128]]] start_tensor_calc=True stop_tensor_calc=False tile_size=(128, 128) tile_position=(0, 0)  layer=timed_kernel
E   Prior WRITE AP: PhysicalAccessPattern(ap=[[1152, 128], [1, 576]], offset=0, dtype=dt.bfloat16, dynamic_ap_info=None, memref='timed_kernel/dsv2.wkvo_162', memsetref='timed_kernel/dsv2.wkvo_162_set', shape_register=None, bass_ap=None)
E   Current READ AP: PhysicalAccessPattern(ap=[[1152, 128], [1, 512]], offset=0, dtype=dt.bfloat16, dynamic_ap_info=None, memref='timed_kernel/dsv2.wkvo_162', memsetref='timed_kernel/dsv2.wkvo_162_set', shape_register=None, bass_ap=None)
E   Shadow view of prior WRITE:36
E   Shadow view of current READ:372
E   Prior Instruction Traceback:
E     File "test_sim_stack_beit_dsv2_gptneo.py", line 1161, in test_tile_stack_beit_dsv2_gptneo
E       _rtest()
E     File "test_sim_stack_beit_dsv2_gptneo.py", line 867, in test_tile_stack_beit_dsv2_gptneo
E       _ret = tile_stack_beit_dsv2_gptneo_kernel(tc, ins, outs)
E     File "src/main.py:6, in tile_stack_beit_dsv2_gptneo_kernel
E       schedule__run(tc, ins, outs)
E     File "src/schedule.py:29, in schedule__run
E       beit_stages__start(k)
E     File "src/beit/stages.py:25, in beit_stages__start
E       common_stream__own(nc, s, done, dsv2_loads__own_tiles(d, k.ins, k.pid), d.wkvo, "beit.x3")
E     File "src/common/stream.py:16, in common_stream__own
E       nc.gpsimd.dma_start(dst, src).then_inc(s.own, 16)
E   Current Instruction Traceback:
E     File "test_sim_stack_beit_dsv2_gptneo.py", line 1161, in test_tile_stack_beit_dsv2_gptneo
E       _rtest()
E     File "test_sim_stack_beit_dsv2_gptneo.py", line 867, in test_tile_stack_beit_dsv2_gptneo
E       _ret = tile_stack_beit_dsv2_gptneo_kernel(tc, ins, outs)
E     File "src/main.py:6, in tile_stack_beit_dsv2_gptneo_kernel
E       schedule__run(tc, ins, outs)
E     File "src/schedule.py:31, in schedule__run
E       beit_stages__feed_forward(k)
E     File "src/beit/stages.py:56, in beit_stages__feed_forward
E       dsv2_start__fold(k)
E     File "src/dsv2/start.py:6, in dsv2_start__fold
E       at = dsv2_weights__fold_own(k.nc, k.arena, k.c, t, s, k.on_dve, (0, 0, 0, 0))
E     File "src/dsv2/weights.py:46, in dsv2_weights__fold_own
E       common_pe__accumulate(nc, out, ((t.down[:, n, :], t.wkvo[:, n, cols]) for n in range(2))).then_inc(s.pe, 1)
E     File "src/common/pe.py:4, in common_pe__accumulate
E       mm = nc.tensor.matmul(out, w, x, start=i == 0, stop=i == len(terms) - 1)
E   caused by RuntimeError: in instruction I-763: OpDebugInfo(OpDebugInfoData { op_name: None, tensorizer_id: None, filename: Some("tile_stack_beit_dsv2_gptneo.py"), lineno: Some(206), bass_funcname: Some("common_pe__accumulate"), kernel_name: Some("test_tile_stack_beit_dsv2_gptneo:timed_kernel"), 
E   (The other workers' errors are in this exception's `raised`, and on stderr.)
1 failed
~~~

## Why

In src/common/stream.py, own triggers two gpsimd DMAs into wkvo, each adding 16 to s.own. The nop behind them raises s.pool, and done lists wkvo under that count. In src/dsv2/weights.py, fold_own makes tensor wait for s.own at 32 before its matmuls read wkvo. With that wait the changed kernel passed. Without it the race detector reported a RaceCondition: the matmul waited for pool at 2, but only for own at 0, against a DMA write that raises own to 16. The runs do not isolate bank 4 in project, sel, the table slices or the new load order.

In both the source before the change and the changed version, a nop's count marks wkvo in done, while tensor waits on the semaphore that the DMAs raise; both passed, and the changed version without that wait raced.

Read before the verdict: src/beit/stages.py:1-80, src/beit/plan.py:1-75, src/dsv2/plan.py:1-80, src/common/arena.py:1-50, src/dsv2/weights.py:1-78, src/common/consts.py:1-80, src/beit/out_proj.py:8-85, src/dsv2/experts.py:1-65.
